# Will this change to a Trainium2 kernel pass its check?

The kernel runs 3 model parts in a row (gemma270, modernb, openelm) on the 8 cores of one Trainium2 chip. It is written with Tile and Bass and kept as a source tree under src/, which a build step joins into one file. The check builds it, runs it in the instruction-level simulator with the race detector on, and compares the outputs with a reference. The source before the change passes.

## The change

~~~diff
--- a/src/modernb/plan.py
+++ b/src/modernb/plan.py
@@ -12,11 +12,11 @@
         Buf("m.key_pos", [512], I32, "late", "late"),
         Buf("m.gap", [512], F32, "late", "late"),
         Buf("m.mask", [512], BF16, "late", "m.att"),
-        Buf("m.x", [DIM_TILES, n], BF16, "g1.postA", "m.out"),
+        Buf("m.x", [DIM_TILES, n], BF16, "g1.attB", "m.out"),
         Buf("m.x1", [DIM_TILES, n], F32, "m.out", "m.ffn"),
         Buf("m.xb", [DIM_TILES, n], BF16, "m.out", "m.out"),
-        Buf("m.h", [DIM_TILES, n], BF16, "g1.postA", "m.qkv"),
-        Buf("m.q", [DIM_TILES, 2, n], BF16, "g1.postA", "m.att"),
+        Buf("m.h", [DIM_TILES, n], BF16, "g1.attB", "m.qkv"),
+        Buf("m.q", [DIM_TILES, 2, n], BF16, "g1.attB", "m.att"),
         Buf("m.mix", [DIM_TILES, n], BF16, "m.att", "m.out"),
         Buf("m.h2", [DIM_TILES, n], BF16, "m.out", "m.ffn"),
         Buf("m.hid", [HIDDEN_TILES, n], BF16, "m.ffn", "m.ffn"),
@@ -24,7 +24,7 @@
         Buf("m.y_rows", [768], BF16, "m.ffn", "end", parts=n),
     ]
     for part in range(2):
-        first = "m.qkv" if part else "g1.postA"
+        first = "m.qkv" if part else "g1.attB"
         b += [
             Buf(f"m.k{part}", [DIM_TILES, HALF], BF16, first, "m.att"),
             Buf(f"m.v{part}", [768], BF16, first, "m.att", parts=HALF),
--- a/src/schedule.py
+++ b/src/schedule.py
@@ -108,12 +108,12 @@
     ffn = Ffn(core, 1, A, [turned])
     with behind(core, *ffn.end):
         ffn.add(warm=False)
-        g_attend.attend(core, 1, B)
         m_qkv.take(core, A)
         core.nc.gpsimd.memset(core.tile("m.q")[:], 0.0)
         ex = m_qkv.exchange(core, 0)
         m_qkv.keys_values(core, 0, ex, (3, 3, 3), gap=0)
         ex.close()
+        g_attend.attend(core, 1, B)
         g_project.project_out(core, 1, B)
         _, done = m_qkv.queries(core, 0, (3, 3))
         g_output.send(core, A, (3, 3))
~~~

## Review

The change moves g_attend.attend(core, 1, B) behind m_qkv.take, the memset of m.q, the exchange and keys_values, and starts several m tiles at g1.attB. What does src/schedule.py run in lines 1 to 80, and in which order do the phases stand there?

~~~text
$ cat -n src/schedule.py | sed -n '1,80p'
1	from src.common import consts, core as core_module
2	from src.common.arena import Arena, Buf
3	from src.common.hw import BF16, F32
4	from src.common.order import as_written, behind
5	from src.common.stream import Stream
6	from src.gemma270 import attend as g_attend, config as g_config, load as g_load, output as g_output, plan as g_plan, project as g_project, qkv as g_qkv
7	from src.gemma270.config import A, B
8	from src.gemma270.ffn import Ffn
9	from src.modernb import attend as m_attend, config as m_config, ffn as m_ffn, load as m_load, output as m_output, plan as m_plan, project as m_project, qkv as m_qkv
10	from src.openelm import attend as o_attend, cache as o_cache, config as o_config, ffn as o_ffn, output as o_output, plan as o_plan, project as o_project, qkv as o_qkv
11	STAGES = ["load"] + g_plan.STAGES[:2] + ["late"] + g_plan.STAGES[2:]
12	STAGES += ["o.cache", "m.qkv", "m.att", "m.out", "m.ffn", "o.qkv", "o.att", "o.out", "o.ffn", "end"]
13	def buffers():
14	    shared = [
15	        Buf("tables", [132], F32, "load", "late"),
16	        Buf("gain_rows", [128], BF16, "load", "load", parts=18),
17	        Buf("gain_rows2", [128], BF16, "load", "late", parts=70),
18	        Buf("gains", [88], F32, "load", "end"),
19	        Buf("ident", [128], BF16, "load", "end"),
20	        Buf("ones", [128], BF16, "load", "end"),
21	        Buf("zeros", [512], BF16, "load", "end"),
22	        Buf("head_ones", [128], BF16, "load", "end"),
23	        Buf("turn", [128], BF16, "late", "end"),
24	        Buf("owner", [4], BF16, "late", "end"),
25	        Buf("mine", [8], F32, "load", "end"),
26	        Buf("where", [2], F32, "load", "late"),
27	        Buf("eps", [8], F32, "load", "end"),
28	    ]
29	    return shared + g_plan.buffers() + m_plan.buffers() + o_plan.buffers()
30	def scale_gains(core, parts):
31	    g = core.tile("gains")
32	    for first, count, scale, shift in parts:
33	        consts.affine(core, g[:, first : first + count], g[:, first : first + count], scale, shift)
34	def begin(core):
35	    core.act.want("Exp")
36	    consts.make(core)
37	    g_load.key_positions(core)
38	    x, turn = g_load.loads(core)
39	    stream, nc = core.stream, core.nc
40	    gains = core.tile("gain_rows"), core.tile("gain_rows2")
41	    stream.aside(nc.scalar, "gains", gains[0], consts.gain_pieces(0, g_config.early_gains(core.ins)))
42	    rows = g_config.late_gains(core.ins) + m_config.gain_rows(core.ins) + o_config.gain_rows(core.ins)
43	    stream.aside(nc.scalar, "late_gains", gains[1], consts.gain_pieces(18, rows))
44	    consts.where(core)
45	    for name, load in (("angles", m_load.loads(core)), ("tables", consts.table_load(core)), ("mine", consts.mine_load(core))):
46	        stream.aside(nc.gpsimd, name, *load)
47	    weights = g_plan.weights(core.ins, 0)
48	    stream.queue([x, weights[0], turn, *weights[1:]])
49	    g_load.x_to_columns(core)
50	    consts.gain_columns(core, gains[0], 0, 18)
51	    root = 640.0**0.5
52	    scale_gains(core, [(g_config.G_A, 10, root, root), (g_config.G_KN, 4, 16.0, 0.0)])
53	    g_load.turns_to_columns(core)
54	def late_gains(core):
55	    consts.gain_columns(core, core.tile("gain_rows2"), 18, 88)
56	    root = 640.0**0.5
57	    scale_gains(core, [(g_config.G_A2, 30, root, root), (m_config.G_A, 24, 768.0**0.5, 0.0), (o_config.G_M, 12, 1536.0**0.5, 0.0), (o_config.G_KN, 1, 8.0, 0.0)])
58	def late_tables(core):
59	    consts.unpack_tables(core)
60	    m_load.key_positions(core)
61	    m_load.to_columns(core)
62	    m_load.mask(core)
63	def gemma(core):
64	    keys, _ = o_plan.cache(core)
65	    ex = g_qkv.exchange(core, 0)
66	    g_qkv.tables(core, 0, "k")
67	    g_qkv.keys_values(core, 0, A, ex)
68	    sent, matmul = g_qkv.keys_values(core, 0, B, ex)
69	    ex.close()
70	    core.stream.queue([*g_plan.weights(core.ins, 1), keys, *m_plan.weights(core.ins)])
71	    g_qkv.tables(core, 0, "q")
72	    with behind(core, matmul), as_written(core, "PE"):
73	        _, turned = g_qkv.queries(core, 0, A)
74	        last = g_qkv.queries(core, 0, B)
75	    core.stream.release("g0.w_k", "g0.w_v", "g0.w_q")
76	    with behind(core, turned, sent):
77	        g_load.mask(core)
78	    with behind(core, *last, sent):
79	        late_gains(core)
80	        late_tables(core)
~~~

Lines 1 to 80 showed the stage list STAGES and gemma() as far as line 80, but not the place of the change. What follows in src/schedule.py from line 81?

~~~text
$ cat -n src/schedule.py | sed -n '81,160p'
81	    second_layer(core, first_layer(core))
82	def first_layer(core):
83	    g_attend.attend(core, 0, A)
84	    g_project.project_out(core, 0, A)
85	    ffn = Ffn(core, 0, A)
86	    with behind(core, *ffn.end):
87	        ffn.add(warm=False)
88	        g_attend.attend(core, 0, B)
89	    core.ex = g_qkv.exchange(core, 1)
90	    g_qkv.tables(core, 1)
91	    g_qkv.keys_values(core, 1, A, core.ex, gap=0)
92	    g_project.project_out(core, 0, B)
93	    core.stream.release("g0.w_o")
94	    _, turned = g_qkv.queries(core, 1, A)
95	    ffn = Ffn(core, 0, B, [turned])
96	    core.stream.release(*g_plan.gated_weights(0))
97	    return ffn
98	def second_layer(core, before):
99	    with behind(core, *before.end):
100	        before.add(warm=False)
101	        g_attend.attend(core, 1, A)
102	    g_qkv.keys_values(core, 1, B, core.ex, gap=0)
103	    core.ex.close()
104	    g_project.project_out(core, 1, A, warm=False)
105	    core.stream.hold(core.tile("g1.keysB"), core.tile("g1.valsB"))
106	    _, turned = g_qkv.queries(core, 1, B)
107	    core.stream.release("g1.w_k", "g1.w_v", "g1.w_q")
108	    ffn = Ffn(core, 1, A, [turned])
109	    with behind(core, *ffn.end):
110	        ffn.add(warm=False)
111	        g_attend.attend(core, 1, B)
112	        m_qkv.take(core, A)
113	        core.nc.gpsimd.memset(core.tile("m.q")[:], 0.0)
114	        ex = m_qkv.exchange(core, 0)
115	        m_qkv.keys_values(core, 0, ex, (3, 3, 3), gap=0)
116	        ex.close()
117	        g_project.project_out(core, 1, B)
118	        _, done = m_qkv.queries(core, 0, (3, 3))
119	        g_output.send(core, A, (3, 3))
120	    core.ex = m_qkv.exchange(core, 1)
121	    core.stream.release("g1.w_o")
122	    ffn = Ffn(core, 1, B, [done])
123	    core.stream.release(*g_plan.gated_weights(1))
124	    with behind(core, *ffn.end):
125	        ffn.add()
126	        m_qkv.take(core, B)
127	def run(tc, stack, ins, outs):
128	    arena = Arena(tc, stack, buffers(), STAGES)
129	    scratch = stack.enter_context(tc.sbuf_pool(name="scratch", bufs=2))
130	    core = core_module.Core(tc, ins, outs, arena, scratch)
131	    core.stream = Stream(core)
132	    begin(core)
133	    gemma(core)
134	    weights = o_plan.weights(core.ins)
135	    core.stream.queue(weights[:1])
136	    m_qkv.keys_values(core, 1, core.ex, (6, 5, 4), gap=1600)
137	    core.ex.close()
138	    last = m_qkv.queries(core, 1, (6, 5))
139	    core.stream.release("m.w_k", "m.w_v", "m.w_q")
140	    with behind(core, *last):
141	        for n in range(5):
142	            o_cache.key_columns(core, n)
143	    core.stream.release("o.k_past")
144	    core.stream.hold(core.tile("m.keys1"), core.tile("m.vals1"))
145	    core.stream.queue([*weights[1:3], *o_plan.cache(core)[1:], *weights[3:]])
146	    m_attend.attend(core)
147	    m_project.project_out(core)
148	    g_output.send(core, B, (5, 6))
149	    core.stream.release("m.w_o")
150	    o_cache.value_rows(core)
151	    core.stream.release("o.v_past")
152	    m_ffn.ffn(core)
153	    core.stream.release("m.w_gate", "m.w_up", "m.w_down")
154	    o_qkv.take(core)
155	    values = o_qkv.values(core, o_qkv.qkv(core))
156	    core.nc.gpsimd.memset(core.tile("o.q")[:], 0.0)
157	    o_qkv.place(core)
158	    for copy in values:
159	        core.nc.scalar.copy(*copy)
160	    m_output.send(core)
~~~

Lines 1 to 80 showed buffers() collecting the Buf declarations, shared ones with their stages and those of the three plans. Which tiles does src/modernb/plan.py declare, and with which first and last stages?

~~~text
$ cat -n src/modernb/plan.py | sed -n '1,70p'
1	from src.common.arena import Buf
2	from src.common.hw import BF16, F32, I32
3	from src.common.stream import rows_of
4	from src.modernb.config import DIM_TILES, HALF, HIDDEN_TILES, TOKENS
5	def buffers():
6	    n = TOKENS
7	    b = [
8	        Buf("m.turn_rows", [2, 4, 32], BF16, "late", "late", parts=n),
9	        Buf("m.turn_raw", [2, 32], BF16, "load", "late", parts=n),
10	        Buf("m.cos", [n], F32, "late", "m.qkv"),
11	        Buf("m.sin", [n], F32, "late", "m.qkv"),
12	        Buf("m.key_pos", [512], I32, "late", "late"),
13	        Buf("m.gap", [512], F32, "late", "late"),
14	        Buf("m.mask", [512], BF16, "late", "m.att"),
15	        Buf("m.x", [DIM_TILES, n], BF16, "g1.postA", "m.out"),
16	        Buf("m.x1", [DIM_TILES, n], F32, "m.out", "m.ffn"),
17	        Buf("m.xb", [DIM_TILES, n], BF16, "m.out", "m.out"),
18	        Buf("m.h", [DIM_TILES, n], BF16, "g1.postA", "m.qkv"),
19	        Buf("m.q", [DIM_TILES, 2, n], BF16, "g1.postA", "m.att"),
20	        Buf("m.mix", [DIM_TILES, n], BF16, "m.att", "m.out"),
21	        Buf("m.h2", [DIM_TILES, n], BF16, "m.out", "m.ffn"),
22	        Buf("m.hid", [HIDDEN_TILES, n], BF16, "m.ffn", "m.ffn"),
23	        Buf("m.y", [DIM_TILES, n], BF16, "m.ffn", "end"),
24	        Buf("m.y_rows", [768], BF16, "m.ffn", "end", parts=n),
25	    ]
26	    for part in range(2):
27	        first = "m.qkv" if part else "g1.postA"
28	        b += [
29	            Buf(f"m.k{part}", [DIM_TILES, HALF], BF16, first, "m.att"),
30	            Buf(f"m.v{part}", [768], BF16, first, "m.att", parts=HALF),
31	            Buf(f"m.keys{part}", [8, DIM_TILES, HALF], BF16, "g1.attB", "m.att"),
32	            Buf(f"m.vals{part}", [2, 768], BF16, "g1.attB", "m.att"),
33	        ]
34	    return b
35	def weights(ins):
36	    w = lambda name: ins[f"modernb_{name}"][:, :]
37	    return [
38	        ("m.w_k", rows_of(w("w_k"), 6), [6, 768]),
39	        ("m.w_v", rows_of(w("w_v"), 6), [6, 768]),
40	        ("m.w_q", rows_of(w("w_q"), 6), [6, 768]),
41	        ("m.w_o", rows_of(w("w_o"), 6), [6, 768]),
42	        ("m.w_gate", rows_of(w("w_gate"), 6), [6, 1152]),
43	        ("m.w_up", rows_of(w("w_up"), 6), [6, 1152]),
44	        ("m.w_down", rows_of(w("w_down"), 9), [9, 768]),
45	    ]
~~~

Lines 1 to 80 showed that the stage order comes partly from g_plan.STAGES. In src/gemma270/plan.py, in which order do the g1 stages stand, and which tiles live to g1.attB or g1.postA?

~~~text
$ cat -n src/gemma270/plan.py | sed -n '1,80p'
1	from src.common.arena import Buf
2	from src.common.hw import BF16, F32, I32
3	from src.common.stream import rows_of
4	from src.gemma270.config import A, DIM_TILES, GROUPS, HIDDEN_TILES, LAYERS, TOKENS
5	STAGES = ["g0.preA", "g0.preB", "g0.attA", "g0.outA", "g0.ffnA", "g0.attB", "g0.postA", "g1.preA", "g0.outB", "g0.ffnB"]
6	STAGES += ["g1.attA", "g1.preB", "g1.outA", "g1.ffnA", "g1.attB", "g1.postA", "g1.outB", "g1.send", "g1.ffnB", "g1.postB"]
7	def buffers():
8	    n = TOKENS
9	    b = [
10	        Buf("g.x_rows", [2, 640], BF16, "load", "load", parts=80),
11	        Buf("g.turn_rows", [2, 2, 128], BF16, "load", "load", parts=80),
12	        Buf("g.cos", [n], F32, "load", "g1.preA"),
13	        Buf("g.sin", [n], F32, "load", "g1.preA"),
14	        Buf("g.key_pos", [256], I32, "load", "g0.preB"),
15	        Buf("g.mask", [256], BF16, "g0.preB", "g1.attB"),
16	    ]
17	    for g in GROUPS:
18	        b.append(Buf("g.x" + g.tag, [DIM_TILES, g.size], F32, "load", "g1.send" if g is A else "m.out"))
19	        first = "g1.send" if g is A else "m.out"
20	        b.append(Buf("g.y" + g.tag, [DIM_TILES, g.size], BF16, first, first))
21	        b.append(Buf("g.y_rows" + g.tag, [2, 640], BF16, first, "end", parts=g.size // 2))
22	    for i in range(LAYERS):
23	        for kind in ("qc", "qs", "kc", "ks"):
24	            b.append(Buf(f"g{i}.{kind}", [2, n], F32, f"g{i}.preA" if i == 0 else "g0.postA", f"g{i}.preB"))
25	        for g in GROUPS:
26	            s, t, m = f"g{i}.", g.tag, g.size
27	            early = "load" if i == 0 else "g0.ffnA"
28	            end = "attB" if g is A else "ffnB"
29	            b += [
30	                Buf(s + "h" + t, [DIM_TILES, m], BF16, s + "pre" + t, s + "pre" + ("B" if i == 0 else t)),
31	                Buf(s + "k" + t, [2, m], BF16, s + "pre" + t, s + "att" + t),
32	                Buf(s + "v" + t, [256], BF16, s + "pre" + t, s + "att" + t, parts=m),
33	                Buf(s + "q" + t, [2, g.blocks, 4, 32], BF16, s + "pre" + t, s + "att" + t),
34	                Buf(s + "qsq" + t, [2, g.blocks, 4, 32], BF16, s + "pre" + t, s + "att" + t),
35	                Buf(s + "rq" + t, [g.blocks], F32, s + "att" + t, s + "att" + t),
36	                Buf(s + "keys" + t, [8, 2, m], BF16, early, s + "attB"),
37	                Buf(s + "vals" + t, [g.key_tiles, 256], BF16, early, s + "attB"),
38	                Buf(s + "mix" + t, [2, 4, m], BF16, s + "att" + t, s + "out" + t),
39	                Buf(s + "h2" + t, [DIM_TILES, m], BF16, s + "out" + t, s + end),
40	                Buf(s + "r2" + t, [m], F32, s + "out" + t, s + end),
41	                Buf(s + "eps2" + t, [m], F32, s + "out" + t, f"g{i}.postA" if g is A else "g1.postB" if i else "g1.preB"),
42	                Buf(s + "hid" + t, [HIDDEN_TILES, m], BF16, s + "ffn" + t, s + end),
43	            ]
44	    return b
45	def weights(ins, i):
46	    w = lambda name: ins[f"gemma270_{name}"][i]
47	    s = f"g{i}."
48	    loads = [
49	        (s + "w_k", rows_of(w("w_k"), 5), [5, 256]),
50	        (s + "w_v", rows_of(w("w_v"), 5), [5, 256]),
51	        (s + "w_q", rows_of(w("w_q"), 5), [5, 1024]),
52	        (s + "w_o", rows_of(w("w_o"), 8), [8, 640]),
53	    ]
54	    for c in range(4):
55	        cols = slice(512 * c, 512 * c + 512)
56	        loads.append((f"{s}w_gate{c}", rows_of(w("w_gate")[:, cols], 5), [5, 512]))
57	        loads.append((f"{s}w_up{c}", rows_of(w("w_up")[:, cols], 5), [5, 512]))
58	        loads.append((f"{s}w_down{c}", rows_of(w("w_down")[cols, :], 4), [4, 640]))
59	    return loads
60	def gated_weights(i):
61	    return [f"g{i}.w_{kind}{c}" for c in range(4) for kind in ("gate", "up", "down")]
~~~

Lines 1 to 80 showed the import of Arena and Buf from src/common/arena.py. How does the arena place tiles by stage?

~~~text
$ cat -n src/common/arena.py | sed -n '1,80p'
1	from src.common.hw import BANK_BYTES, BANK_F32, BF16, F32, P, width
2	SBUF_BYTES = 207 * 1024
3	SCRATCH_BYTES = 27 * 1024 + 512
4	class Buf:
5	    def __init__(self, name, shape, dtype, first, last, parts=P):
6	        self.name, self.shape, self.dtype, self.first, self.last, self.parts = name, list(shape), dtype, first, last, parts
7	        size = width(dtype)
8	        for n in shape:
9	            size *= n
10	        self.bytes = -(-size // 32) * 32
11	        self.offset = None
12	def lay_out(bufs, stages):
13	    order = {s: i for i, s in enumerate(stages)}
14	    top, done = 0, []
15	    for b in sorted(bufs, key=lambda b: -b.bytes):
16	        lo, hi = order[b.first], order[b.last]
17	        assert lo <= hi, b.name
18	        near = sorted((d for d in done if order[d.first] <= hi and order[d.last] >= lo), key=lambda d: d.offset)
19	        at = 0
20	        for d in near:
21	            if at + b.bytes <= d.offset:
22	                break
23	            at = max(at, d.offset + d.bytes)
24	        b.offset = at
25	        done.append(b)
26	        top = max(top, at + b.bytes)
27	    return top
28	class Arena:
29	    def __init__(self, tc, stack, bufs, stages):
30	        self.bufs = {b.name: b for b in bufs}
31	        assert len(self.bufs) == len(bufs)
32	        self.fixed = lay_out(bufs, stages)
33	        self.ring_bytes = (SBUF_BYTES - SCRATCH_BYTES - self.fixed) // 64 * 64
34	        print("bytes: fixed", self.fixed, "ring", self.ring_bytes)
35	        assert self.ring_bytes > 0
36	        self.sbuf = stack.enter_context(tc.sbuf_pool(name="arena", bufs=1))
37	        self.psum = stack.enter_context(tc.psum_pool(name="banks", bufs=1))
38	        self.at = 0
39	        self.count = 0
40	        self.tiles = {}
41	    def tile(self, name):
42	        if name not in self.tiles:
43	            b = self.bufs[name]
44	            self.tiles[name] = self.sbuf.tile([b.parts, *b.shape], b.dtype, name=f"a_{b.name}", tag=f"a_{b.name}", offset=b.offset)
45	        return self.tiles[name]
46	    def chunk(self, name, shape, dtype=BF16, parts=P):
47	        at, self.at = self.last_chunk = self.next_chunk(shape, dtype)
48	        return self.sbuf.tile([parts, *shape], dtype, name=f"w_{name}", tag=f"w_{name}", offset=self.fixed + at)
49	    def next_chunk(self, shape, dtype=BF16):
50	        size = width(dtype)
51	        for n in shape:
52	            size *= n
53	        size = -(-size // 64) * 64
54	        at = self.at if self.at + size <= self.ring_bytes else 0
55	        return at, at + size
56	    def bank(self, first, shape, dtype=F32, parts=P):
57	        size = width(dtype)
58	        for n in shape:
59	            size *= n
60	        banks = -(-size // BANK_BYTES)
61	        assert first + banks <= 8
62	        self.count += 1
63	        whole = self.psum.tile([P, banks * BANK_F32 * 4 // width(dtype)], dtype, name=f"b{first}_{self.count}", tag=f"b{first}_{self.count}", offset=first * BANK_BYTES)
64	        return whole
65	def view(tile, *dims, parts=P, start=0):
66	    n = 1
67	    for d in dims:
68	        n *= d
69	    flat = tile[0:parts, start : start + n]
70	    if len(dims) == 1:
71	        return flat
72	    names = "abcd"[: len(dims)]
73	    return flat.rearrange(f"p ({' '.join(names)}) -> p {' '.join(names)}", **dict(zip(names, dims)))
~~~

lay_out in src/common/arena.py lines 12 to 27 keeps tiles apart by their stage ranges, so g1.attB starts now separate the m tiles from the g1.attB tiles, at a likely cost in ring bytes. Open hazards: layout size, exchange semaphores. How do take, exchange and keys_values work in src/modernb/qkv.py?

~~~text
$ cat -n src/modernb/qkv.py | sed -n '1,80p'
1	from src.common import rope
2	from src.common.arena import view
3	from src.common.exchange import Exchange
4	from src.common.hw import ACT, ALU, BF16, F32, P
5	from src.common.matmul import chain, cols, project
6	from src.common.order import as_written
7	from src.modernb.config import DIM_TILES, G_A, HALF, TOKENS
8	from src.modernb.norm import layer_norm
9	def cut_of(part):
10	    return slice(part * HALF, (part + 1) * HALF)
11	def exchange(core, part):
12	    return Exchange(core, [core.tile(f"m.{t}{part}") for t in ("keys", "vals")], 2)
13	def take(core, g):
14	    last = min(g.first + g.size, 2 * TOKENS)
15	    src = core.tile("g.x" + g.tag)[:, :, 0 : last - g.first].rearrange("p k (i s) -> p k i s", s=2)[:, :, :, 1]
16	    dst = core.tile("m.x")[:, :, g.first // 2 : last // 2]
17	    core.nc.vector.tensor_copy(dst[:, 0:5, :], src)
18	    core.nc.vector.tensor_copy(dst[:, 5, :], src[:, 0, :])
19	def turned(core, banks, weight, h, part, scale):
20	    nc = core.nc
21	    shape = [P, DIM_TILES, HALF]
22	    ps = view(core.arena.bank(banks[0], [DIM_TILES * HALF]), DIM_TILES, HALF)
23	    for o in range(DIM_TILES):
24	        project(core, ps[:, o, :], weight, cols(o), h, DIM_TILES)
25	    x = core.tmp("m_raw", shape, BF16)
26	    nc.scalar.activation(x[:], ps, ACT.Copy, scale=scale)
27	    a, b = core.tmp("work_a", shape, F32), core.tmp("work_b", shape, F32)
28	    spread = lambda t: core.tile(t)[:, cut_of(part)].unsqueeze(1).to_broadcast(shape)
29	    nc.vector.tensor_tensor(a[:], x[:], spread("m.cos"), ALU.mult)
30	    ps, done = rope.rotated(core, banks[1], x[:].rearrange("p k n -> p (k n)"))
31	    nc.vector.tensor_tensor(b[:], ps.rearrange("p (k n) -> p k n", n=HALF), spread("m.sin"), ALU.mult)
32	    return a, b, done
33	def keys_values(core, part, ex, banks, gap):
34	    nc, w = core.nc, core.stream
35	    x, h = (core.tile(t)[:, :, cut_of(part)] for t in ("m.x", "m.h"))
36	    k, v, keys, vals = (core.tile(f"m.{t}{part}") for t in ("k", "v", "keys", "vals"))
37	    with as_written(core, "PE"):
38	        layer_norm(core, h, x, x, G_A, banks[0:2], gap)
39	        a, b, _ = turned(core, banks[1:3], w["m.w_k"], h, part, 1.0)
40	        nc.vector.tensor_tensor(k[:], a[:], b[:], ALU.add)
41	        ex.gather(keys[:].rearrange("p r k n -> p r (k n)"), k[:].rearrange("p k n -> p (k n)"), "R p f -> S p R f", keys)
42	        for half in range(2):
43	            ps, out = core.arena.bank(banks[half], [384]), slice(384 * half, 384 * half + 384)
44	            chain(core, ps[0:HALF, 0:384], [(h[:, d, :], w["m.w_v"][:, d, out]) for d in range(DIM_TILES)])
45	            nc.scalar.copy(v[:, out], ps[0:HALF, 0:384])
46	        ex.gather(vals[:], v[:], "R (j i) e -> S (R i) j e", vals, i=16)
47	def queries(core, part, banks):
48	    with as_written(core, "PE"):
49	        a, b, matmul = turned(core, banks, core.stream["m.w_q"], core.tile("m.h")[:, :, cut_of(part)], part, 0.125)
50	    for head in range(2):
51	        rows = slice(64 * head, 64 * head + 64)
52	        done = core.nc.vector.tensor_tensor(core.tile("m.q")[rows, :, head, cut_of(part)], a[rows], b[rows], ALU.add)
53	    return matmul, done
~~~

The diff of src/schedule.py moves attend(core, 1, B) from before m_qkv.exchange(core, 0) to after its close. Which exchanged tiles and which semaphore waits does attend in src/gemma270/attend.py use?

~~~text
$ cat -n src/gemma270/attend.py | sed -n '1,80p'
1	from src.common import softmax
2	from src.common.arena import view
3	from src.common.hw import BF16, P
4	from src.common.matmul import chain
5	from src.gemma270.config import A, B
6	from src.gemma270.qkv import row_scales
7	BANK_KEYS = 512
8	def key_tile(j):
9	    return (A, j) if j < A.key_tiles else (B, j - A.key_tiles)
10	def scores(core, i, g, b):
11	    s = f"g{i}."
12	    q = core.tile(s + "q" + g.tag)[:, :, b - g.first_block]
13	    n = 256 * (b + 1)
14	    out = []
15	    for first in range(0, n, BANK_KEYS):
16	        size = min(BANK_KEYS, n - first)
17	        masked = first + size == n
18	        owner, j = key_tile(first // P)
19	        keys = core.tile(s + "keys" + owner.tag)
20	        pick = lambda e: keys[:, :, e, 16 * j : 16 * j + size // 8].rearrange("p r (j i) -> p j r i", i=16)
21	        ps = core.arena.bank(g.score_banks[core.scores % len(g.score_banks)], [size])
22	        core.scores += 1
23	        for e in range(2):
24	            core.nc.tensor.matmul(ps[:, 0:size], q[:, e].rearrange("p h q -> p (h q)"), pick(e), start=e == 0, stop=e == 1 and not masked)
25	        if masked:
26	            core.nc.tensor.matmul(ps[:, size - 256 : size], core.tile("ident")[:], core.tile("g.mask")[:], start=False, stop=True)
27	        out.append(ps[:, 0:size])
28	    return out
29	def mix(core, i, g, b, p):
30	    nc, s = core.nc, f"g{i}."
31	    tiles = 2 * (b + 1)
32	    pt = core.tmp("turned", [P, 10, P], BF16)
33	    for first in range(0, tiles, 4):
34	        size = min(4, tiles - first)
35	        ps = view(core.arena.bank(g.turn_banks[core.turns % 2], [512], BF16), 4, P)
36	        for j in range(size):
37	            nc.tensor.transpose(ps[:, j, :], p[:, (first + j) * P : (first + j + 1) * P], core.tile("ident")[:])
38	        copy = nc.vector.tensor_copy if core.turns % 2 else nc.scalar.copy
39	        copy(pt[:, first : first + size, :], ps[:, 0:size, :])
40	        core.turns += 1
41	    ps = view(core.arena.bank(g.mix_bank, [256]), 2, P)
42	    for e in range(2):
43	        pairs = []
44	        for j in range(tiles):
45	            owner, t = key_tile(j)
46	            pairs.append((core.tile(s + "vals" + owner.tag)[:, t, e * P : (e + 1) * P], pt[:, j, :]))
47	        chain(core, ps[:, e, :], pairs)
48	    first = 32 * (b - g.first_block)
49	    out = core.tile(s + "mix" + g.tag)[:, :, :, first : first + 32]
50	    copy = nc.vector.tensor_copy if b % 2 else nc.scalar.copy
51	    copy(out, ps.rearrange("p e (h q) -> p e h q", h=4))
52	def attend(core, i, g):
53	    row_scales(core, i, g)
54	    core.turns = core.scores = 0
55	    waiting = None
56	    rq = core.tile(f"g{i}.rq{g.tag}")
57	    for b in range(g.first_block, g.first_block + g.blocks):
58	        parts = scores(core, i, g, b)
59	        p = core.tmp("probs", [P, 1280], BF16)
60	        outs = [p[:, BANK_KEYS * c : BANK_KEYS * c + x.shape[1]] for c, x in enumerate(parts)]
61	        inv = softmax.exponentials(core, outs, parts, rq[:, b - g.first_block : b - g.first_block + 1])
62	        softmax.normalize(core, outs, inv)
63	        if waiting:
64	            mix(core, i, g, *waiting)
65	        waiting = (b, p)
66	    mix(core, i, g, *waiting)
~~~

src/gemma270/attend.py holds no raw wait; it reads the keys and vals tiles and banks through arena.bank, while m_qkv.exchange builds Exchange. What semaphores and waits does src/common/exchange.py set, and what does close do?

~~~text
$ cat -n src/common/exchange.py | sed -n '1,80p'
1	from contextlib import ExitStack
2	from src.common.hw import ALL_CORES
3	class Exchange:
4	    def __init__(self, core, outs, sems):
5	        self.stack = ExitStack()
6	        self.cc = self.stack.enter_context(core.tc.collective(replica_groups=ALL_CORES, shared_outs=[o[:] for o in outs], sems=sems))
7	        self.slot = 0
8	    def gather(self, dst, src, pattern, whole, **sizes):
9	        sem = self.cc.sems[self.slot]
10	        self.slot += 1
11	        inc = self.cc.remote_dma_broadcast_einops(dst, src, remote_sem=sem, repeat=pattern, sizes=sizes or None)
12	        self.cc.wait_inc(sem, inc, acquire=[whole[:]])
13	        return self.cc.last_trigger
14	    def close(self):
15	        self.stack.close()
~~~

src/gemma270/plan.py lines 22 to 43 gave the stage ranges of the layer-1 tiles; group sizes and banks come from config. What are g.size, blocks, key_tiles and the bank numbers of A and B in src/gemma270/config.py?

~~~text
$ cat -n src/gemma270/config.py | sed -n '1,60p'
1	LAYERS = 2
2	DIM_TILES = 5
3	DIM = 640
4	HEADS = 4
5	HEAD = 256
6	HIDDEN_TILES = 16
7	EPS = 1e-6
8	TOKENS = 160
9	class Group:
10	    def __init__(self, tag, first, size, hidden_step, **banks):
11	        self.tag, self.first, self.size = tag, first, size
12	        self.cols = slice(first, first + size)
13	        self.blocks = size // 32
14	        self.first_block = first // 32
15	        self.key_tiles = size // 16
16	        self.hidden_step = hidden_step
17	        self.score_banks, self.turn_banks, self.mix_bank = banks["scores"], banks["turn"], banks["mix"]
18	        self.out_bank, self.sum_bank, self.query_banks = banks["out"], banks["sums"], banks["queries"]
19	A = Group("A", 0, 64, 4, scores=(4, 5), turn=(0, 1), mix=6, out=3, sums=3, queries=(6,))
20	B = Group("B", 64, 96, 2, scores=(4, 5, 6, 7), turn=(0, 1), mix=2, out=2, sums=1, queries=(6, 2))
21	GROUPS = (A, B)
22	HIDDEN_BANKS = (0, 1, 7)
23	KEY_BANK, VALUE_BANK = 4, 5
24	G_A, G_QN, G_KN, G_A2, G_M, G_M2 = 0, 10, 14, 18, 28, 38
25	def gain_row(ins, name, first, count):
26	    return ins[f"gemma270_{name}"].rearrange("l (k p) -> (l k) p", p=128), first, count, 1
27	def early_gains(ins):
28	    return [gain_row(ins, *x) for x in (("g_a", G_A, 10), ("g_kn", G_KN, 4), ("g_qn", G_QN, 4))]
29	def late_gains(ins):
30	    return [gain_row(ins, *x) for x in (("g_a2", G_A2, 10), ("g_m", G_M, 10), ("g_m2", G_M2, 10))]
~~~

The keys_values lines 38 to 46 of src/modernb/qkv.py use stream weights. How are holds, releases and chunk reuse written in src/common/stream.py?

~~~text
$ cat -n src/common/stream.py | sed -n '32,57p'
32	    def queue(self, loads):
33	        self.waiting += loads
34	        self.pump()
35	    def release(self, *names):
36	        for name in names:
37	            del self.live[name]
38	        self.pump()
39	    def pump(self):
40	        while self.waiting and (len(self.waiting[0]) == 2 or self.free(self.waiting[0][2])):
41	            x = self.waiting.pop(0)
42	            self.into(*x) if len(x) == 2 else self.load(*x)
43	    def free(self, shape):
44	        lo, hi = self.core.arena.next_chunk(shape)
45	        return all(hi <= a or b <= lo for a, b in self.live.values())
46	    def hold(self, *tiles):
47	        self.held += tiles
48	    def __getitem__(self, name):
49	        return self.tiles[name]
50	def short_rows(dst, src):
51	    n = src.shape[-1]
52	    if n < 2 * ROW:
53	        return [(dst, src)]
54	    at = lambda t, c: t[(*[slice(None)] * (len(t.shape) - 1), slice(c, min(c + ROW, n)))]
55	    return [(at(dst, c), at(src, c)) for c in range(0, n, ROW)]
56	def rows_of(ap, tiles):
57	    return ap.rearrange("(k p) n -> p k n", k=tiles)
~~~

Ring and fixed bytes must be worked out from the declared tiles. src/modernb/qkv.py uses TOKENS and HALF, and the plans use shape constants. What values do the constants have?

~~~text
$ grep -rnE '^(TOKENS|HALF|DIM_TILES|HIDDEN_TILES|[A-Z_, 0-9]+) = ' src
src/main.py:3:CORES = ("core_a", "core_b", "hbm")
src/modernb/config.py:1:TOKENS = 64
src/modernb/config.py:2:HALF = 32
src/modernb/config.py:3:DIM = 768
src/modernb/config.py:4:DIM_TILES = 6
src/modernb/config.py:5:PAIRS = 6
src/modernb/config.py:6:HIDDEN_TILES = 9
src/modernb/config.py:7:KEY_TILES = 4
src/modernb/config.py:8:EPS = 1e-5
src/modernb/config.py:9:WINDOW = 64
src/modernb/config.py:10:G_A, G_M = 48, 54
src/modernb/ffn.py:6:STEP = 3
src/modernb/ffn.py:7:RING, OUT_BANK = (3, 4, 5), 0
src/modernb/attend.py:6:SCORE_BANKS, TURN_BANKS, MIX_BANKS = (0, 1, 2), (3, 4), (5, 6)
src/modernb/attend.py:7:SIGNALS = ("scores", "top", "exp", "inverse", "scaled", "turned", "act_copy", "dve_copy", "mixed", "act_out", "dve_out")
src/schedule.py:11:STAGES = ["load"] + g_plan.STAGES[:2] + ["late"] + g_plan.STAGES[2:]
src/common/to_first.py:5:NODE = 128
src/common/acttable.py:2:SETS = {"Exp": "natural_log_exp_and_others", "Ln": "natural_log_exp_and_others", "Gelu_apprx_tanh": "gelu_apprx_tanh_and_others", "Silu": "silu_and_others"}
src/common/warm.py:3:BANK = 7
src/common/warm.py:4:COLUMN_NS = 0.83
src/common/arena.py:2:SBUF_BYTES = 207 * 1024
src/common/arena.py:3:SCRATCH_BYTES = 27 * 1024 + 512
src/common/gated.py:3:LAG = 2
src/common/stream.py:1:RING = 6
src/common/stream.py:2:ROW = 512
src/common/hw.py:2:BF16, F32, I32 = mybir.dt.bfloat16, mybir.dt.float32, mybir.dt.int32
src/common/hw.py:3:ACT, ALU, AX = mybir.ActivationFunctionType, mybir.AluOpType, mybir.AxisListType
src/common/hw.py:4:P = 128
src/common/hw.py:5:CORES = 8
src/common/hw.py:6:ALL_CORES = [list(range(CORES))]
src/common/hw.py:7:BANK_BYTES = 2048
src/common/hw.py:8:BANK_F32 = 512
src/common/hw.py:9:NEG = -(2.0**100)
src/gemma270/config.py:1:LAYERS = 2
src/gemma270/config.py:2:DIM_TILES = 5
src/gemma270/config.py:3:DIM = 640
src/gemma270/config.py:4:HEADS = 4
src/gemma270/config.py:5:HEAD = 256
src/gemma270/config.py:6:HIDDEN_TILES = 16
src/gemma270/config.py:7:EPS = 1e-6
(71 lines in all)
~~~

Lay_out by hand gives a top of 45920 against 40928. The attend lines call row_scales(core, i, g) before the first score. Which banks do row_scales and the neighbouring functions in src/gemma270/qkv.py use?

~~~text
$ cat -n src/gemma270/qkv.py | sed -n '1,75p'
1	from src.common import norms, rope
2	from src.common.arena import view
3	from src.common.exchange import Exchange
4	from src.common.hw import ACT
5	from src.common.matmul import chain, cols, project
6	from src.common.order import as_written
7	from src.gemma270.config import DIM, DIM_TILES, EPS, G_A, G_KN, G_QN, GROUPS, HEAD, KEY_BANK, VALUE_BANK
8	def tables(core, i, kinds="kq"):
9	    s = f"g{i}."
10	    cos, sin = core.tile("g.cos"), core.tile("g.sin")
11	    for kind in kinds:
12	        first = G_KN if kind == "k" else G_QN
13	        lo, hi = core.gain(first + 2 * i), core.gain(first + 2 * i + 1)
14	        rope.pair_tables(core, core.tile(f"{s}{kind}c"), core.tile(f"{s}{kind}s"), cos[:], sin[:], lo, hi)
15	def exchange(core, i):
16	    return Exchange(core, [core.tile(f"g{i}.{t}{g.tag}") for g in GROUPS for t in ("keys", "vals")], 4)
17	def keys_values(core, i, g, ex, gap=1200):
18	    s, n, w = f"g{i}.", g.size, core.stream
19	    x, h, k, v = (core.tile(t + g.tag) for t in ("g.x", s + "h", s + "k", s + "v"))
20	    all_keys, all_vals = core.tile(s + "keys" + g.tag), core.tile(s + "vals" + g.tag)
21	    with as_written(core, "PE"):
22	        norms.rms_scale(core, h[:], x, core.gain_block(G_A + 5 * i, DIM_TILES, n), core.arena.bank(g.sum_bank, [n])[:, 0:n], DIM, EPS, gap)
23	        ps = view(core.arena.bank(KEY_BANK, [2 * n]), 2, n)
24	        for e in range(2):
25	            project(core, ps[:, e, :], w[s + "w_k"], cols(e), h, DIM_TILES)
26	        ps_v = core.arena.bank(VALUE_BANK, [256])
27	        chain(core, ps_v[0:n, 0:256], [(h[:, d, :], w[s + "w_v"][:, d, :]) for d in range(DIM_TILES)])
28	        sums = core.arena.bank(g.sum_bank, [n])[:, 0:n]
29	        norm_sums = norms.column_sums(core, sums, norms.squares(core, ps, [2, n]), 2)
30	        r = norms.rstd(core, sums, HEAD, EPS)
31	        c, sn = (core.tile(f"{s}k{t}")[:, :, g.cols] for t in "cs")
32	        rope.turn_key(core, k, ps, c, sn, r, n)
33	        ex.gather(all_keys[:].rearrange("p r e n -> p r (e n)"), k[:].rearrange("p e n -> p (e n)"), "R p f -> S p R f", all_keys)
34	        core.nc.scalar.copy(v[:], ps_v[0:n, 0:256])
35	        return ex.gather(all_vals[:], v[:], "R (j i) e -> S (R i) j e", all_vals, i=16), norm_sums
36	def queries(core, i, g):
37	    s, n = f"g{i}.", g.size
38	    h, q, sq = (core.tile(s + t + g.tag) for t in ("h", "q", "qsq"))
39	    heads = 512 // (2 * n)
40	    c, sn = (core.tile(f"{s}q{x}")[:, :, g.cols] for x in "cs")
41	    for j, first in enumerate(range(0, 4, heads)):
42	        ps = core.arena.bank(g.query_banks[j], [heads * 2 * n])[:, 0 : heads * 2 * n].rearrange("p (h e n) -> p h e n", h=heads, e=2)
43	        for a in range(heads):
44	            for e in range(2):
45	                done = project(core, ps[:, a, e, :], core.stream[s + "w_q"], cols(2 * (first + a) + e), h, DIM_TILES)
46	        part = slice(first, first + heads)
47	        rows = lambda t, e: t[:, e, :, part, :].rearrange("p b h q -> p h b q")
48	        for e in range(2):
49	            core.nc.scalar.activation(rows(sq, e), ps[:, :, e, :].rearrange("p h (b q) -> p h b q", q=32), ACT.Square)
50	        turned = rope.turn_queries(core, lambda e: rows(q, e), ps, c, sn, heads, n)
51	    return done, turned
52	def row_scales(core, i, g):
53	    s = f"g{i}."
54	    sq = core.tile(s + "qsq" + g.tag)
55	    sums = core.arena.bank(g.sum_bank, [g.blocks])
56	    for b in range(g.blocks):
57	        flat = lambda e: sq[:, e, b].rearrange("p h q -> p (h q)")
58	        chain(core, sums[:, b : b + 1], [(flat(e), core.tile("ones")[:, 0:1]) for e in range(2)])
59	    norms.rstd(core, sums[:, 0 : g.blocks], HEAD, EPS, out=core.tile(s + "rq" + g.tag))
~~~

Remaining question: does the changed kernel build, order its accesses and match?

## Verdict

1. The change traces attend(1, B) after take, memset and exchange 0. m.x, m.h, m.q, m.k0 and m.v0 now start at g1.attB.
2. Bytes: lay_out separates overlapping stage ranges (src/common/arena.py 12-27). The B inputs live to g1.attB, g1.mixB to g1.outB (src/gemma270/plan.py 28-38), so no early m tile shares their bytes.
3. Size: lay_out by hand gives a top of 45920 instead of 40928. With 207*1024 - 28160 - 45920, rounded to 64, the ring has 137856 bytes instead of 142848. Pumping by src/common/stream.py 39-45 then wraps at g1.w_up1 rather than g1.w_down1. After line 96 of src/schedule.py, m.w_k, m.w_v, m.w_q and m.w_o end at 87040, where g1.w_k starts, so line 115 finds its weights.
4. Exchange: wait_inc acquires keysB and valsB; this stays slightly open.
5. Banks: keys_values uses bank 3; attend B uses 4-7, 0, 1, 2 and sum bank 1.
6. Values: attend B does not write g.xA or the m tiles; project_out(1, B) and take(B) still follow it.
7. The weightiest risk, the smaller ring, comes out closed.

Forecast: passes.

## The check

~~~text
tile_stack_gemma270_modernb_openelm.py: 44 modules, 1657 lines
Relative error of output 0 in the simulator: 5.274e-03
Relative error of output 1 in the simulator: 6.055e-03
Relative error of output 2 in the simulator: 6.588e-03
1 passed
~~~

## What the pass rests on

The changed kernel passed with errors of 5.274e-03 to 6.588e-03, so the question is which guard carries it. The stage starts of the early m tiles are the candidate: m.x starting at g1.postA may lie on g1.valsA. What do the docs say of two tiles placed at overlapping offsets, and which tile waits?

~~~text
$ grep -rnE 'offset=|overlapping (tiles|bytes|offset)|tile slot|program order.*(tile|slot)' docs/trainium-docs/programming-models/02-tile.md
(library or docs, not printed)
~~~

The break candidate needs an exact view of when an older tile gives its bytes up. Where in lib/concourse does the tile pool stub define tile with an offset argument and its rule for overlap?

~~~text
$ grep -rnE 'offset.*(overlap|bytes|slot|earlier|release)|overlap.*(offset|tile)|waiting for tile slot' lib/concourse/tile_rust.pyi
(library or docs, not printed)
~~~

Line 48 of the 02-tile page says that, where tiles placed with offset= overlap, the first write of a tile waits for the last use of tiles written earlier on its bytes; the stub grep gave no rule, just an unrelated priority line. What do lines 20 to 75 of that page say of slots, tag rotation and the outcome when a waiting tile holds up the earlier tile's last use?

~~~text
$ cat -n docs/trainium-docs/programming-models/02-tile.md | sed -n '20,78p'
(library or docs, not printed)
~~~

The rule for overlapping tiles placed with offset= is that a first write waits for the last use of tiles written earlier on the same bytes. What do the docs say of slots of one tag being taken in the order of the kernel text and of a slot deadlock?

~~~text
$ grep -rnE 'deadlock|slots? .*(order|turn|rotat)' docs/trainium-docs/programming-models/02-tile.md
(library or docs, not printed)
~~~

Line 62 of the 02-tile page adds that the compile stops at an instruction that reads one tile while writing a different one on the same bytes; the deadlock grep pointed to a diagram line alone and did not show the slot order. Which lines of lib/concourse/tile_rust.pyi say whether the slots of one tag are taken in traced order?

~~~text
$ grep -rnE '[Ss]lot.*(order|traced|free|tag|tile)|(order|traced|tag|tile).* slots?\b|alloc.*order|bufs' lib/concourse/tile_rust.pyi
(library or docs, not printed)
~~~

The stub lines did not show that tag slots go in traced order, so starting m.x at g1.postA again may just wait. The sharper guard is a start that precedes the first write: m.q is set at line 112 of src/schedule.py. Does declaring m.q later block g1.hidB?

The start stage g1.attB of m.q makes lay_out keep m.q apart from g1.hidB (stage g1.ffnB). Started at m.qkv, m.q falls by the same placement to bytes 0 to 1536, inside g1.hidB at 0 to 3072. Line 112 writes m.q first and m_attend at line 146 uses it last. The first write of g1.hidB in Ffn(1, B), line 122, would then wait for m_attend, which needs that feed-forward through take(B). The kernel should deadlock on tile bytes at the build.

~~~diff
--- a/src/modernb/plan.py
+++ b/src/modernb/plan.py
@@ -16,7 +16,7 @@
         Buf("m.x1", [DIM_TILES, n], F32, "m.out", "m.ffn"),
         Buf("m.xb", [DIM_TILES, n], BF16, "m.out", "m.out"),
         Buf("m.h", [DIM_TILES, n], BF16, "g1.attB", "m.qkv"),
-        Buf("m.q", [DIM_TILES, 2, n], BF16, "g1.attB", "m.att"),
+        Buf("m.q", [DIM_TILES, 2, n], BF16, "m.qkv", "m.att"),
         Buf("m.mix", [DIM_TILES, n], BF16, "m.att", "m.out"),
         Buf("m.h2", [DIM_TILES, n], BF16, "m.out", "m.ffn"),
         Buf("m.hid", [HIDDEN_TILES, n], BF16, "m.ffn", "m.ffn"),
~~~

Deadlock at the build: Tile's scheduler likely reports instructions waiting for a tile slot, with a_g1.hidB held up by a_m.q, and the 8 cores never run.

~~~text
tile_stack_gemma270_modernb_openelm.py: 44 modules, 1657 lines
E   concourse.bass_interp.DeadlockException: Deadlock detected!
E   Tile w_m.w_down_3460 (needed by I-5816, InstRemoteWaitInc from src/common/stream.py:21) is waiting for a slot of tag 'w_m.w_down' (without tag= or offset=, a tile's tag is its name) of pool 'arena' (bufs=1); live tiles on the bytes of that tag's free slots: w_g1.w_down0_474, w_g1.w_gate0_464, w_g1.w_up0_469.
E   Tile w_o.w_q_3494 (needed by I-5821, InstRemoteWaitInc from src/common/stream.py:21) is waiting for a slot of tag 'w_o.w_q' (without tag= or offset=, a tile's tag is its name) of pool 'arena' (bufs=1); live tiles on the bytes of that tag's free slots: w_g1.w_down1_612, w_g1.w_down2_1456, w_g1.w_gate2_617, w_g1.w_up2_622.
E   Tile w_o.w_k_3738 (needed by I-5828, InstRemoteWaitInc from src/common/stream.py:21) is waiting for a slot of tag 'w_o.w_k' (without tag= or offset=, a tile's tag is its name) of pool 'arena' (bufs=1); live tiles on the bytes of that tag's free slots: w_g1.w_down2_1456, w_g1.w_gate3_1461.
E   Tile w_o.w_v_3744 (needed by I-5833, InstRemoteWaitInc from src/common/stream.py:21) is waiting for a slot of tag 'w_o.w_v' (without tag= or offset=, a tile's tag is its name) of pool 'arena' (bufs=1); live tiles on the bytes of that tag's free slots: w_g1.w_gate3_1461, w_g1.w_up3_1865.
E   Tile w_o.v_past_3749 (needed by I-5838, InstRemoteWaitInc from src/common/stream.py:21) is waiting for a slot of tag 'w_o.v_past' (without tag= or offset=, a tile's tag is its name) of pool 'arena' (bufs=1); live tiles on the bytes of that tag's free slots: w_g1.w_down3_1870, w_g1.w_up3_1865, w_o.k_past_1875.
E   Tile w_o.w_ox_3756 (needed by I-5843, InstRemoteWaitInc from src/common/stream.py:21) is waiting for a slot of tag 'w_o.w_ox' (without tag= or offset=, a tile's tag is its name) of pool 'arena' (bufs=1); live tiles on the bytes of that tag's free slots: w_m.w_k_1882, w_o.k_past_1875.
E   Tile w_o.w_oy_3766 (needed by I-5848, InstRemoteWaitInc from src/common/stream.py:21) is waiting for a slot of tag 'w_o.w_oy' (without tag= or offset=, a tile's tag is its name) of pool 'arena' (bufs=1); live tiles on the bytes of that tag's free slots: w_m.w_k_1882, w_m.w_v_1887.
E   Tile w_o.w_gate_3773 (needed by I-5853, InstRemoteWaitInc from src/common/stream.py:21) is waiting for a slot of tag 'w_o.w_gate' (without tag= or offset=, a tile's tag is its name) of pool 'arena' (bufs=1); live tiles on the bytes of that tag's free slots: w_m.w_q_1892, w_m.w_v_1887.
E   Tile w_o.w_up_4468 (needed by I-5907, InstRemoteWaitInc from src/common/stream.py:21) is waiting for a slot of tag 'w_o.w_up' (without tag= or offset=, a tile's tag is its name) of pool 'arena' (bufs=1); live tiles on the bytes of that tag's free slots: w_m.w_gate_2180, w_m.w_o_1897, w_m.w_q_1892.
E   Tile w_o.w_down_4473 (needed by I-5912, InstRemoteWaitInc from src/common/stream.py:21) is waiting for a slot of tag 'w_o.w_down' (without tag= or offset=, a tile's tag is its name) of pool 'arena' (bufs=1); live tiles on the bytes of that tag's free slots: w_m.w_gate_2180.
E   Tile act_4267 (needed by I-5897, InstRemoteWaitInc from src/common/gated.py:24) is waiting for a slot of tag 'act' (without tag= or offset=, a tile's tag is its name) of pool 'scratch' (bufs=2); all of that tag's slots are held by act_3118, act_3119.
E   Tile a_g.yA_2920 (needed by I-2922, InstTensorCopy from src/gemma270/output.py:8) is waiting for a slot of tag 'a_g.yA' (without tag= or offset=, a tile's tag is its name) of pool 'arena' (bufs=1); live tiles on the bytes of that tag's free slots: a_m.q_2507.
E   Tile b0_143_3778 (needed by I-5866, InstRemoteWaitInc from src/modernb/attend.py:85) is waiting for a slot of tag 'b0_143' (without tag= or offset=, a tile's tag is its name) of pool 'banks' (bufs=1); live tiles on the bytes of that tag's free slots: b0_122_3115.
E   Tile a_m.hid_4262 (needed by I-5892, InstRemoteWaitInc from src/common/gated.py:24) is waiting for a slot of tag 'a_m.hid' (without tag= or offset=, a tile's tag is its name) of pool 'arena' (bufs=1); live tiles on the bytes of that tag's free slots: a_m.keys1_3102, a_m.vals1_3103.
E   Tile b2_145_3780 (needed by I-5868, InstRemoteWaitInc from src/modernb/attend.py:85) is waiting for a slot of tag 'b2_145' (without tag= or offset=, a tile's tag is its name) of pool 'banks' (bufs=1); live tiles on the bytes of that tag's free slots: b2_121_3113.
E   If the tiles on a line above must be live at the same time, raise bufs= for their tag or give some of them another tag.
E   If tiles on the same bytes must be live at the same time, give one of them other bytes, for example with offset= or a larger ring window.
Core 0 deadlocked waiting for tile slot w_m.w_down_3460 (space=SB, bytes=1769472, tag=Some("w_m.w_down_arena_95")) in I-5816
Core 0 deadlocked waiting for tile slot w_o.w_q_3494 (space=SB, bytes=2359296, tag=Some("w_o.w_q_arena_95")) in I-5821
Core 0 deadlocked waiting for tile slot w_o.w_k_3738 (space=SB, bytes=589824, tag=Some("w_o.w_k_arena_95")) in I-5828
Core 0 deadlocked waiting for tile slot w_o.w_v_3744 (space=SB, bytes=589824, tag=Some("w_o.w_v_arena_95")) in I-5833
Core 0 deadlocked waiting for tile slot w_o.v_past_3749 (space=SB, bytes=1179648, tag=Some("w_o.v_past_arena_95")) in I-5838
Core 0 deadlocked waiting for tile slot w_o.w_ox_3756 (space=SB, bytes=1572864, tag=Some("w_o.w_ox_arena_95")) in I-5843
Core 0 deadlocked waiting for tile slot w_o.w_oy_3766 (space=SB, bytes=1572864, tag=Some("w_o.w_oy_arena_95")) in I-5848
Core 0 deadlocked waiting for tile slot w_o.w_gate_3773 (space=SB, bytes=1376256, tag=Some("w_o.w_gate_arena_95")) in I-5853
Core 0 deadlocked waiting for tile slot w_o.w_up_4468 (space=SB, bytes=1376256, tag=Some("w_o.w_up_arena_95")) in I-5907
Core 0 deadlocked waiting for tile slot w_o.w_down_4473 (space=SB, bytes=1572864, tag=Some("w_o.w_down_arena_95")) in I-5912
Core 0 deadlocked waiting for tile slot act_4267 (space=SB, bytes=65536, tag=Some("act_scratch_101")) in I-5897
Core 0 deadlocked waiting for tile slot a_g.yA_2920 (space=SB, bytes=81920, tag=Some("a_g.yA_arena_95")) in I-2922
Core 0 deadlocked waiting for tile slot b0_143_3778 (space=PSUM, bytes=262144, tag=Some("b0_143_banks_98")) in I-5866
Core 0 deadlocked waiting for tile slot a_m.hid_4262 (space=SB, bytes=147456, tag=Some("a_m.hid_arena_95")) in I-5892
Core 0 deadlocked waiting for tile slot b2_145_3780 (space=PSUM, bytes=262144, tag=Some("b2_145_banks_98")) in I-5868
(cores stuck: [0]; every core's waits and its program are in check.log)
1 failed
~~~

## Why

The verdict held. lay_out in src/common/arena.py keeps tiles with overlapping stage ranges apart; the changed plan declares m.q from g1.attB to m.att, which includes g1.send, the stage of g.yA. By 02-tile.md, where tiles placed with offset= overlap, a tile's first write waits for the last use of those written before it on the same bytes. The break bears this out for m.q: begun at m.qkv but still first written by the memset ahead of g_output.send, it left a_g.yA waiting on its bytes, and Tile's scheduler deadlocked at the build. The forecast named a_g1.hidB, which the messages do not list as waiting. No run restored g1.postA, so the runs do not isolate whether g1.attB was needed. In these runs, m.q held with a declared range that included g1.send, and the build deadlocked when it began at m.qkv.

Read before the verdict: src/schedule.py:1-80, src/schedule.py:81-160, src/modernb/plan.py:1-70, src/gemma270/plan.py:1-80, src/common/arena.py:1-80, src/modernb/qkv.py:1-80, src/gemma270/attend.py:1-80, src/common/exchange.py:1-80, src/gemma270/config.py:1-60, src/common/stream.py:32-57, src/gemma270/qkv.py:1-75.
